# Will this change to a Trainium2 kernel pass its check?

The kernel runs 3 model parts in a row (bertl, olmo1, exaone) on the 8 cores of one Trainium2 chip. It is written with Tile and Bass and kept as a source tree under src/, which a build step joins into one file. The check builds it, runs it in the instruction-level simulator with the race detector on, and compares the outputs with a reference. The source before the change passes.

## The change

~~~diff
--- a/src/bertl/plan.py
+++ b/src/bertl/plan.py
@@ -14,7 +14,7 @@
     rows += [("b_wo", 147 * KB, (P, 1024), BF, "start", "b_out")]
     for i, n in enumerate(SPREAD):
         rows += [(f"b_{n}A", (183 + i) * KB, (P, 512), BF, "b_attend", "b_close"), (f"b_{n}B", 15 * KB + 512 * i, (P, 256), BF, "b_attend", "o_out")]
-    rows += [("b_vecA", 3 * KB, (2, 6, 512), BF, "start", "b_close"), ("b_vecB", 9 * KB, (4, 6, 256), BF, "start", "o_out")]
+    rows += [("b_vecA", 3 * KB, (2, 6, 512), BF, "start", "b_close"), ("b_vecB", 12 * KB, (4, 6, 256), BF, "start", "o_out")]
     rows += [("b_xo", 189 * KB, (96, 1024), BF, "start", "b_out")]
     rows += [(f"b_b{n}", 192 * KB + 32 * i, (P, 4 if n == "up" else 1), F32, "start", "b_down") for i, n in enumerate(("q", "k", "up"))]
     rows += [("b_bv", 192 * KB + 256, (P, P), BF, "start", "b_attend")]
@@ -33,6 +33,6 @@
         width = 512 if n == "A" else 256
         rows += [(f"b_x1t{n}", at, (P, width), BF, "b_out", "b_up"), (f"b_xg{n}", to * KB, (P, 8, width), BF, "b_out", "b_down")]
     for i, n in enumerate((*pieces("A"), *pieces("B"))):
-        rows += [(f"b_{x}{n}", (at + 2 * i) * KB, (P, 1024), BF, "b_attend", "o_out" if n in pieces("B") else "b_close") for x, at in (("s", 69), ("g", 81))]
+        rows += [(f"b_{x}{n}", (at + 2 * i) * KB, (P, 1024), BF, "b_attend", last) for x, at, last in (("s", 69, "o_enter"), ("g", 81, "o_out" if n in pieces("B") else "b_close"))]
     return rows
 
--- a/src/common/softmax.py
+++ b/src/common/softmax.py
@@ -40,9 +40,10 @@
         nc.vector.wait_ge(self.exped.sem, 2 * u + 2)
         with nc.allow_low_precision(reason="operand of a matmul with the identity"):
             self.recip.up(nc.vector.reciprocal(self.inv[:, u, :], self.sm[:, u % 2, 2:4]))
-    def turn(self, u):
+    def turn(self, u, wait=True):
         nc, m = self.k.nc, self.width(u)
-        nc.tensor.wait_ge(self.exped.sem, 2 * u + 2)
+        if wait:
+            nc.tensor.wait_ge(self.exped.sem, 2 * u + 2)
         if u >= 2:
             nc.tensor.wait_ge(*self.copied_at(u - 2))
         bank = self.tbank[u % len(self.tbank)][:].bitcast(BF)
--- a/src/exaone/keys.py
+++ b/src/exaone/keys.py
@@ -1,9 +1,9 @@
 from src.common.base import BF, P
 from src.common.order import end
-def run(k, lo, hi):
+def run(k, lo, hi, by_act=False):
     nc, t = k.nc, k.t
     flipped, by_ve, by_ac, freed = k.pe[0], k.ve[0], k.ac[0], {}
-    banks = [k.bank[i] for i in (3, 0, 1, 2)]
+    banks = [k.bank[i] for i in (1, 2, 4, 0)]
     with k.section(f"e_keys{lo}") as ends:
         for u in range(lo, hi):
             bank = banks[u % 4][:].bitcast(BF)
@@ -14,7 +14,7 @@
                 ins = nc.tensor.transpose(bank[:, i * P : (i + 1) * P], src, t["ident"][:])
             made = flipped.up(ins)
             out = t[f"e_kT{u // 2}"][:, 2 * (u % 2) : 2 * (u % 2) + 2, :].rearrange("p b s -> p (b s)")
-            engine, copy, by = (nc.scalar, nc.scalar.copy, by_ac) if u % 2 else (nc.vector, nc.vector.tensor_copy, by_ve)
+            engine, copy, by = (nc.scalar, nc.scalar.copy, by_ac) if by_act or u % 2 else (nc.vector, nc.vector.tensor_copy, by_ve)
             engine.wait_ge(flipped.sem, made)
             freed[u] = by.sem, by.up(copy(out, bank))
             end(ends, by, t[f"e_kT{u // 2}"], banks[u % 4])
--- a/src/olmo1/attend.py
+++ b/src/olmo1/attend.py
@@ -12,7 +12,8 @@
         ins = nc.tensor.matmul(to[:, lo:m], t["ident"][:], t["causal"][:], start=False, stop=True)
     soft.scored.up(ins)
 def mix(k, soft, u, i, po, count):
-    k.nc.tensor.wait_ge(*soft.copied_at(u))
+    if soft:
+        k.nc.tensor.wait_ge(*soft.copied_at(u))
     for h in range(2):
         for j in range(i + 1):
             ins = k.nc.tensor.matmul(po[:, h, i % 2 * P : i % 2 * P + P], k.t["o_v"][:, j, h * P : (h + 1) * P], k.t["o_pT"][:, i % 2, h, j * P : (j + 1) * P], start=j == 0, stop=j == i, skip_group_check=True)
@@ -43,7 +44,6 @@
         nc.tensor.wait_ge(turned.sem, 6)
         score(k, soft, 0, 0)
         score(k, soft, 1, 1)
-        made.up(qkv.project(k, 1, 1, bank[5]))
         soft.turn(0)
         mix(k, soft, 0, 0, po, mixed)
         nc.tensor.wait_ge(*soft.copied_at(0))
@@ -55,9 +55,6 @@
                 ins = soft.spread(ro[:, h, u * P : (u + 1) * P], u, h)
         mixed.up(ins)
         mix(k, soft, 1, 1, po, mixed)
-        for v in range(2):
-            ins = qkv.values(k, 1, v, bank[7])
-        made.up(ins)
         for h in range(2):
             nc.vector.wait_ge(raw.sem, 3 + 2 * h)
             if h:
@@ -82,7 +79,7 @@
         soft.expo(1)
         nc.scalar.wait_ge(mixed.sem, 2)
         kept.up(nc.scalar.copy(t["o_r"][:], ro))
-        end(ends, made, t["o_ng"], *(t[f"o_raw{n}"] for n in "qkv"), t["swap"], bank[3], bank[5], bank[7])
+        end(ends, made, t["o_ng"], *(t[f"o_raw{n}"] for n in "qkv"), t["swap"], bank[3])
         end(ends, mixed, t["o_qk0"], t["o_qk1"], t["o_v"], t["o_p"], t["o_pT"], t["o_inv"], t["ident"], t["causal"])
         end(ends, soft.exped, *bank[0:2], t["o_sm"])
         end(ends, soft.copied, bank[4])
@@ -90,6 +87,14 @@
         end(ends, kept, bank[2])
         end(ends, turned, t["o_rope"], t["o_cst"])
         end(ends, scaled, t["o_mixT0"], t["o_r"], bank[6])
+def rest(k):
+    t, made = k.t, k.pe[3]
+    with k.section("o_rest") as ends:
+        made.up(qkv.project(k, 1, 1, k.bank[5]))
+        for v in range(2):
+            ins = qkv.values(k, 1, v, k.bank[7])
+        made.up(ins)
+        end(ends, made, t["o_ng"], *(t[f"o_raw{n}"] for n in "qkv"), k.bank[5], k.bank[7])
 def second(k):
     nc, t, bank = k.nc, k.t, k.bank
     made, raw, turned = k.pe[3], k.ac[3], k.ve[4]
@@ -107,38 +112,49 @@
         end(ends, made, t["swap"])
         end(ends, raw, t["o_v"], bank[7])
         end(ends, turned, t["o_rope"], t["o_cst"], t["o_qk0"], t["o_qk1"], bank[3], bank[5])
-def unit(k, i):
-    nc, t, bank = k.nc, k.t, k.bank
-    a, b, to = ((0, 1, 4), (3, 5, 7))[i - 2]
-    scores = [bank[j][:, 0 : (i + 1) * P].unsqueeze(1) for j in (a, b)]
-    last = i == 3
-    soft = Softmax(k, lambda u: (i + 1) * P, lambda u: scores, [bank[to]], t["o_p"], t["o_sm"], t["o_inv"][:, i - 2 : i - 1, :])
-    mixed, kept, scaled = k.pe[2], k.ac[1], k.ve[3]
-    po, ro = (bank[j][:].rearrange("p (h c) -> p h c", h=2) for j in (6, 2))
-    with k.section(f"o_unit{i}") as ends:
-        score(k, soft, 0, i)
-        soft.best(0)
-        soft.expo(0)
-        soft.inverse(0)
-        soft.turn(0)
-        copy(k, soft, 0, i)
-        if last:
-            nc.tensor.wait_ge(soft.recip.sem, 1)
-            for h in range(2):
-                for u in range(2):
-                    ins = k.nc.tensor.matmul(ro[:, h, u * P : (u + 1) * P], t["o_inv"][:, u, h : h + 1].to_broadcast([P, P]), t["ident"][:], start=True, stop=True, skip_group_check=True)
-            mixed.up(ins)
-            nc.scalar.wait_ge(mixed.sem, 1)
-            kept.up(nc.scalar.copy(t["o_r"][:], ro))
-            end(ends, kept, bank[2])
-        mix(k, soft, 0, i, po, mixed)
-        end(ends, mixed, t["o_qk0"], t["o_qk1"], t["o_v"], t["o_p"], t["o_pT"], t["ident"], t["causal"], *([t["o_inv"]] if last else [bank[6]]))
-        end(ends, soft.exped, bank[a], bank[b], t["o_sm"])
-        end(ends, soft.copied, bank[to])
-        end(ends, soft.recip, t["o_sm"], t["o_inv"])
-        if last:
-            nc.vector.wait_ge(kept.sem, 1)
-            nc.vector.wait_ge(mixed.sem, 2)
-            scale(k, 1, po, scaled)
-            end(ends, scaled, t["o_mixT1"], t["o_r"], bank[6])
+class Late:
+    def __init__(self, k, i):
+        self.k, self.i = k, i
+        self.a, self.b, self.to = ((0, 1, 4), (3, 5, 7))[i - 2]
+        scores = [k.bank[j][:, 0 : (i + 1) * P].unsqueeze(1) for j in (self.a, self.b)]
+        self.soft = Softmax(k, lambda u: (i + 1) * P, lambda u: scores, [k.bank[self.to]], k.t["o_p"], k.t["o_sm"], k.t["o_inv"][:, i - 2 : i - 1, :])
+        self.po, self.ro = (k.bank[j][:].rearrange("p (h c) -> p h c", h=2) for j in (6, 2))
+    def score(self):
+        k, t, soft = self.k, self.k.t, self.soft
+        with k.section(f"o_score{self.i}") as ends:
+            score(k, soft, 0, self.i)
+            soft.best(0)
+            soft.expo(0)
+            soft.inverse(0)
+            end(ends, soft.scored, t["o_qk0"], t["o_qk1"], t["ident"], t["causal"])
+            end(ends, soft.exped, k.bank[self.a], k.bank[self.b], t["o_p"], t["o_sm"])
+            end(ends, soft.recip, t["o_sm"], t["o_inv"])
+    def turn(self):
+        k, t, soft = self.k, self.k.t, self.soft
+        with k.section(f"o_turn{self.i}") as ends:
+            soft.turn(0, wait=False)
+            copy(k, soft, 0, self.i)
+            end(ends, soft.flipped, t["o_p"], t["ident"])
+            end(ends, soft.copied, t["o_pT"], k.bank[self.to])
+    def mix(self):
+        k, t, nc = self.k, self.k.t, self.k.nc
+        mixed, kept, scaled = k.pe[2], k.ac[1], k.ve[3]
+        last = self.i == 3
+        with k.section(f"o_mix{self.i}") as ends:
+            if last:
+                for h in range(2):
+                    for u in range(2):
+                        ins = nc.tensor.matmul(self.ro[:, h, u * P : (u + 1) * P], t["o_inv"][:, u, h : h + 1].to_broadcast([P, P]), t["ident"][:], start=True, stop=True, skip_group_check=True)
+                mixed.up(ins)
+                nc.scalar.wait_ge(mixed.sem, 1)
+                kept.up(nc.scalar.copy(t["o_r"][:], self.ro))
+                end(ends, kept, k.bank[2])
+                end(ends, mixed, t["o_inv"], t["ident"])
+            mix(k, None, 0, self.i, self.po, mixed)
+            end(ends, mixed, t["o_v"], t["o_pT"], k.bank[6])
+            if last:
+                nc.vector.wait_ge(kept.sem, 1)
+                nc.vector.wait_ge(mixed.sem, 2)
+                scale(k, 1, self.po, scaled)
+                end(ends, scaled, t["o_mixT1"], t["o_r"], k.bank[6])
 
--- a/src/olmo1/ffn.py
+++ b/src/olmo1/ffn.py
@@ -21,18 +21,18 @@
             acted.up(nc.scalar.activation(t["o_sgA"][:, j, :], k.bank[j % 4][:, 0:256], ACT.Silu))
         end(ends, made, *(t[f"o_wg{i}"] for i in range(8)), t["o_hgA"])
         end(ends, acted, t["o_sgA"], *(k.bank[j % 4] for j in range(lo, min(hi, lo + 4))))
-def ups(k, name):
+def ups(k, lo, hi):
     nc, t = k.nc, k.t
     made, done = k.pe[0], k.ve[0]
-    with k.section(f"o_ups{name}") as ends:
-        for j in range(8):
-            if j >= 4:
-                nc.tensor.wait_ge(done.sem, j - 3)
-            made.up(project(k, name, "u", j, k.bank[j % 4]))
-            nc.vector.wait_ge(made.sem, j + 1)
+    with k.section(f"o_ups{lo}") as ends:
+        for j in range(lo, hi):
+            if j >= lo + 4:
+                nc.tensor.wait_ge(done.sem, j - lo - 3)
+            made.up(project(k, "A", "u", j, k.bank[j % 4]))
+            nc.vector.wait_ge(made.sem, j - lo + 1)
             done.up(nc.vector.tensor_tensor(by_piece(t["o_hid"][:, j, :], 2), by_core(k.bank[j % 4][:, 0:256], 2), by_core(t["o_sgA"][:, j, :], 2), ALU.mult))
-        end(ends, made, t[f"o_hg{name}"], *(t[f"o_wu{i}"] for i in range(8)))
-        end(ends, done, t["o_sgA"], t["o_hid"], *k.bank[0:4])
+        end(ends, made, t["o_hgA"], *(t[f"o_wu{i}"] for i in range(8)))
+        end(ends, done, t["o_sgA"], t["o_hid"], *(k.bank[j % 4] for j in range(lo, min(hi, lo + 4))))
 def gate_up(k, name, lo, hi):
     nc, t = k.nc, k.t
     made = {"g": k.pe[0], "u": k.pe[1]}
--- a/src/olmo1/plan.py
+++ b/src/olmo1/plan.py
@@ -1,14 +1,14 @@
 from src.common.arena import KB
 from src.common.base import BF, F32, P
 def table():
-    rows = [(f"o_raw{n}", (131 + 8 * i) * KB, (P, 16, 256), BF, "b_up" if i else "b_out", "o_qkv") for i, n in enumerate("qkv")]
+    rows = [(f"o_raw{n}", at * KB, (P, 16, 256), BF, first, "o_qkv") for n, at, first in (("q", 155, "start"), ("k", 139, "b_up"), ("v", 147, "b_up"))]
     rows += [("o_fold", 163 * KB, (P, 4, 256), F32, "b_out", "b_down")]
-    rows += [(f"o_cs{i}", (12 + i) * KB, (P, 4, P), BF, "start", "o_enter") for i in range(2)]
-    rows += [("vec_a", 14 * KB, (P, 4, 4), BF, "start", "b_flip"), ("cols", 205 * KB + 512, (P, 16), F32, "b_flip", "b_down")]
+    rows += [(f"o_cs{i}", (9 + i) * KB, (P, 4, P), BF, "start", "o_enter") for i in range(2)]
+    rows += [("vec_a", 11 * KB, (P, 4, 4), BF, "start", "b_flip"), ("cols", 205 * KB + 512, (P, 16), F32, "b_flip", "b_down")]
     rows += [("o_cst", 194 * KB, (P, 2, 512), BF, "o_enter", "o_qkv")]
     rows += [("o_n0", 96 * KB, (P, 512), BF, "b_close", "o_enter"), ("o_nt", 97 * KB, (P, 512), BF, "b_close", "o_enter")]
     rows += [("o_ng", 175 * KB, (P, 8, 512), BF, "o_enter", "o_qkv")]
-    rows += [("o_rope", 3 * KB, (P, 4, 2, 256), BF, "o_qkv", "o_attend")]
+    rows += [("o_rope", 77 * KB, (P, 4, 2, 256), BF, "o_qkv", "o_attend")]
     rows += [(f"o_qk{h}", (188 + 2 * h) * KB, (P, 2, 512), BF, "o_qkv", "o_attend") for h in range(2)]
     rows += [("o_v", 192 * KB, (P, 4, 256), BF, "o_qkv", "o_attend")]
     rows += [("o_p", 184 * KB, (P, 2, 2, 512), BF, "o_attend", "o_attend"), ("o_pT", 163 * KB, (P, 2, 2, 512), BF, "o_attend", "o_attend")]
@@ -16,12 +16,12 @@
     rows += [("o_r", 201 * KB, (P, 2, 256), BF, "o_attend", "o_attend")]
     rows += [("o_sm", 205 * KB + 704, (P, 2, 4), F32, "o_attend", "o_attend"), ("o_inv", 205 * KB + 736, (P, 2, 2), BF, "o_attend", "o_attend")]
     rows += [("o_st0", 205 * KB + 768, (P, 12), F32, "b_close", "o_enter")]
-    rows += [("o_wo", 155 * KB, (P, 2, 2048), BF, "b_out", "o_out")]
-    for n, x, at in (("A", "s", (135, 139)), ("A", "g", (81, 85)), ("B", "s", (131, 151)), ("B", "g", (69, 73))):
+    rows += [("o_wo", 131 * KB, (P, 2, 2048), BF, "b_out", "o_out")]
+    for n, x, at in (("A", "s", (123, 127)), ("A", "g", (81, 85)), ("B", "s", (147, 151)), ("B", "g", (69, 73))):
         rows += [(f"o_{x}{n}{h}", at[h] * KB, (P, 2048), BF, "o_attend", "o_out") for h in range(2)]
     rows += [(f"o_wg{i}", (35 + 4 * i) * KB, (P, 2, 1024), BF, "o_qkv", "o_upB") for i in range(8)]
     rows += [(f"o_wu{i}", (67 + 4 * i) * KB, (P, 2, 1024), BF, "o_ffnA", "o_upB") for i in range(8)]
-    rows += [(f"o_wd{j}", (99 + 4 * j) * KB, (P, 2048), BF, "b_out", "o_downB") for j in range(8)]
+    rows += [(f"o_wd{j}", (99 + 4 * j) * KB, (P, 2048), BF, "o_out" if j < 6 else "o_ffnA", "o_downB") for j in range(8)]
     rows += [("o_gm", 183 * KB, (P, 512), BF, "o_attend", "o_out"), ("o_vec", 200 * KB, (4, 512), BF, "o_qkv", "o_out"), ("o_hid", 131 * KB, (P, 8, 256), BF, "o_ffnA", "o_downB")]
     rows += [("o_u", 196 * KB, (P, 512), F32, "o_out", "e_keys")]
     rows += [("o_sgA", 163 * KB, (P, 8, 256), BF, "o_ffnA", "o_ffnA")]
--- a/src/schedule.py
+++ b/src/schedule.py
@@ -31,7 +31,7 @@
     e_qkv.tables(k)
     b_loads.hidden(k, gate=(k.pe[2], 3))
     b_loads.own(k)
-    e_loads.past(k, "k", 0, 2)
+    o_loads.projections(k, "q")
     bridge(k, 7, 14)
     b_flip.run(k)
     out, got = ({n: [t[f"b_{x}{p}"] for p in pieces(n)] for n in "AB"} for x in "sg")
@@ -44,8 +44,7 @@
         o_tables.columns(k)
         b_out.spread(k, ("g_a", "b_a"))
         b_out.residual(k)
-        o_loads.projections(k, "q", gate=(k.pe[0], 1))
-        bridge(k, 5, 4)
+        bridge(k, 5, 8)
         b_out.add(k, "A")
         b_out.norm(k, "A", A)
         b_out.add(k, "B")
@@ -58,7 +57,6 @@
     o_fold.run(k, "q")
     bridge(k, 3, 6)
     o_loads.projections(k, "kv", gate=(k.pe[1], 1))
-    o_loads.output(k)
     with meeting(k, [*got["A"], *got["B"], t["o_ng"]], sems=4) as m:
         b_ffn.up(k, "A")
         for i in (0, 2):
@@ -66,8 +64,7 @@
             scatter(m, i // 2, got["A"][i : i + 2], out["A"][i : i + 2])
         b_ffn.up(k, "B")
         o_fold.run(k, "k")
-        e_loads.past(k, "k", 2, 4, gate=(k.pe[3], 1))
-        o_loads.hidden(k, "g", (0, 1))
+        o_loads.output(k, gate=(k.pe[3], 1))
         b_close.run(k, "A")
         b_ffn.down(k, "B", 0, 1)
         o_enter.norm(k)
@@ -78,47 +75,60 @@
     o_fold.run(k, "v")
     o_tables.run(k)
     o_enter.residual(k)
-    bridge(k, 7, 16)
+    bridge(k, 7, 24)
 def olmo1(k):
     t = k.t
     o_loads.gain(k)
-    o_loads.hidden(k, "g", range(2, 8), gate=(k.pe[3], 1))
+    e_loads.past(k, "k", 0, 4, gate=(k.pe[3], 1))
+    o_loads.hidden(k, "g", range(6))
     out, got = ({n: [t[f"o_{x}{n}{h}"] for h in range(2)] for n in "AB"} for x in "sg")
+    late = {i: o_attend.Late(k, i) for i in (2, 3)}
     with meeting(k, [*got["A"], *got["B"], t["o_hgA"]], sems=3) as m:
         o_attend.first(k)
         o_out.project(k, "A")
         scatter(m, 0, got["A"], out["A"])
+        o_attend.rest(k)
+        e_keys.run(k, 0, 2)
         o_attend.second(k)
-        o_attend.unit(k, 2)
+        e_keys.run(k, 2, 4)
+        late[2].score()
         o_out.spread(k)
-        o_loads.down(k, 0, 2, gate=(k.pe[1], 1))
+        o_loads.hidden(k, "g", (6, 7), gate=(k.pe[1], 1))
+        o_loads.down(k, 0, 1)
         o_out.add(k, "A")
         o_out.norm(k, "A")
         o_out.flip(k, "A")
         gather(m, 2, t["o_hgA"][:], t["o_htA"][:])
-        o_attend.unit(k, 3)
+        late[2].turn()
+        b_close.run(k, "B")
+        e_keys.run(k, 4, 6)
+        late[2].mix()
+        e_keys.run(k, 6, 8)
+        late[3].score()
+        o_ffn.gates(k, 0, 1)
+        late[3].turn()
+        o_ffn.gates(k, 1, 2)
+        late[3].mix()
+        o_ffn.gates(k, 2, 3)
         o_out.project(k, "B")
         scatter(m, 1, got["B"], out["B"])
     y0 = {n: k.nc.dram_tensor(f"y0{n}", [8, 128, g.width], BF) for n, g in GROUPS}
-    b_close.run(k, "B")
-    e_keys.run(k, 0, 8)
+    o_ffn.gates(k, 3, 7)
     e_attend.clear(k)
-    o_ffn.gates(k, 0, 3)
     o_out.add(k, "B")
     o_loads.hidden(k, "u", range(8))
-    o_loads.down(k, 2, 8)
+    o_loads.down(k, 1, 8)
     e_loads.queries(k)
     e_loads.past(k, "v", 0, 4)
     with meeting(k, [t["o_hgB"], *y0.values()]) as m:
-        o_ffn.gates(k, 3, 4)
+        o_ffn.gates(k, 7, 8)
         o_out.norm(k, "B")
-        o_ffn.gates(k, 4, 6)
+        o_ffn.ups(k, 0, 2)
         o_out.flip(k, "B")
-        o_ffn.gates(k, 6, 8)
         gather(m, 0, t["o_hgB"][:], t["o_htB"][:])
         for i, n in enumerate("AB"):
             gather(m, 1 + i, y0[n][:, :, :], t[f"b_y0{n}"][:])
-    o_ffn.ups(k, "A")
+        o_ffn.ups(k, 2, 8)
     store_y0(k, y0)
 def shares_of(k, name):
     return ([[k.t[f"o_d{x}{name}{h}{i}"] for h in range(2)] for i in range(3)] for x in "sg")
~~~

## Review

The diff moves tiles in two plan files, splits the late attention units into stages, and drops one wait before the transposes. The first question is how src/schedule.py orders the phases before the change and which sections stand next to each other.

~~~text
$ cat -n src/schedule.py | sed -n '1,80p'
1	from src.bertl import attend as b_attend, close as b_close, ffn as b_ffn, flip as b_flip, loads as b_loads, out as b_out
2	from src.bertl import plan as b_plan
3	from src.bertl.config import A, B, GROUPS, pieces
4	from src.common import consts
5	from src.common.base import BF
6	from src.common.exchange import gather, gather_rows, meeting, scatter
7	from src.common.first import Stores
8	from src.common.warm import bridge
9	from src.exaone import attend as e_attend, ffn as e_ffn, keys as e_keys, loads as e_loads, out as e_out
10	from src.exaone import plan as e_plan, qkv as e_qkv
11	from src.olmo1 import attend as o_attend, close as o_close, enter as o_enter, ffn as o_ffn, fold as o_fold, loads as o_loads, out as o_out
12	from src.olmo1 import plan as o_plan, qkv as o_qkv, tables as o_tables
13	from src.olmo1.config import PARTS
14	LIFE = ["start", "b_flip", "b_qkv", "b_attend", "b_out", "b_up", "b_down", "b_close", "o_enter", "o_qkv", "o_attend", "o_out", "e_keys"]
15	LIFE += ["o_ffnA", "o_closeA", "e_qkv", "e_attend", "e_flip", "e_mix", "e_out", "e_norm", "e_ffn", "e_close", "o_upB", "o_downB", "o_closeB", "end"]
16	def place(k, arena):
17	    for table in (consts.table("start", "end"), b_plan.table(), o_plan.table(), e_plan.table()):
18	        arena.place(table, LIFE)
19	def run(k):
20	    bertl(k)
21	    olmo1(k)
22	    group_b(k)
23	def bertl(k):
24	    t = k.t
25	    b_loads.first(k)
26	    k.stores = Stores(k)
27	    consts.make(k.nc, t)
28	    b_loads.vectors(k)
29	    o_loads.first(k)
30	    e_loads.first(k)
31	    e_qkv.tables(k)
32	    b_loads.hidden(k, gate=(k.pe[2], 3))
33	    b_loads.own(k)
34	    e_loads.past(k, "k", 0, 2)
35	    bridge(k, 7, 14)
36	    b_flip.run(k)
37	    out, got = ({n: [t[f"b_{x}{p}"] for p in pieces(n)] for n in "AB"} for x in "sg")
38	    with meeting(k, [*got["A"], *got["B"], t["b_xgA"], t["b_xgB"]], sems=4) as m:
39	        b_attend.run(k)
40	        b_out.project(k, "A")
41	        scatter(m, 0, got["A"], out["A"])
42	        b_out.project(k, "B")
43	        scatter(m, 1, got["B"], out["B"])
44	        o_tables.columns(k)
45	        b_out.spread(k, ("g_a", "b_a"))
46	        b_out.residual(k)
47	        o_loads.projections(k, "q", gate=(k.pe[0], 1))
48	        bridge(k, 5, 4)
49	        b_out.add(k, "A")
50	        b_out.norm(k, "A", A)
51	        b_out.add(k, "B")
52	        b_out.flip(k, "A", A)
53	        gather(m, 2, t["b_xgA"][:], t["b_x1tA"][:])
54	        b_out.norm(k, "B", B)
55	        b_out.flip(k, "B", B)
56	        gather(m, 3, t["b_xgB"][:], t["b_x1tB"][:])
57	    b_out.spread(k, ("g_m", "b_m"))
58	    o_fold.run(k, "q")
59	    bridge(k, 3, 6)
60	    o_loads.projections(k, "kv", gate=(k.pe[1], 1))
61	    o_loads.output(k)
62	    with meeting(k, [*got["A"], *got["B"], t["o_ng"]], sems=4) as m:
63	        b_ffn.up(k, "A")
64	        for i in (0, 2):
65	            b_ffn.down(k, "A", i, i + 2)
66	            scatter(m, i // 2, got["A"][i : i + 2], out["A"][i : i + 2])
67	        b_ffn.up(k, "B")
68	        o_fold.run(k, "k")
69	        e_loads.past(k, "k", 2, 4, gate=(k.pe[3], 1))
70	        o_loads.hidden(k, "g", (0, 1))
71	        b_close.run(k, "A")
72	        b_ffn.down(k, "B", 0, 1)
73	        o_enter.norm(k)
74	        b_ffn.down(k, "B", 1, 2)
75	        o_enter.flip(k)
76	        gather(m, 3, t["o_ng"][:], t["o_nt"][:])
77	        scatter(m, 2, got["B"], out["B"])
78	    o_fold.run(k, "v")
79	    o_tables.run(k)
80	    o_enter.residual(k)
~~~

The lines show LIFE at 14-15 and the calls of bertl, where b_close A runs in the second meeting. The diff names src/common/order.py as the home of end. The next question is how a section frees, waits and clears counts.

~~~text
$ cat -n src/common/order.py | sed -n '1,50p'
1	from contextlib import contextmanager
2	class Count:
3	    def __init__(self, tc, name):
4	        self.sem, self.n, self.past = tc.alloc_semaphore(name), 0, 0
5	    def up(self, ins, by=1):
6	        ins.then_inc(self.sem, by)
7	        self.n += by
8	        return self.n
9	class Kit:
10	    def __init__(self, tc, ins, outs):
11	        self.tc, self.nc, self.ins, self.outs = tc, tc.nc, ins, outs
12	        for name, n in (("pe", 4), ("ac", 4), ("ve", 5), ("po", 3)):
13	            setattr(self, name, [Count(tc, f"{name}{i}") for i in range(n)])
14	        self.counts = [*self.pe, *self.ac, *self.ve, *self.po]
15	        self.t = {}
16	    @contextmanager
17	    def section(self, name):
18	        for c in self.counts:
19	            c.past, c.n = c.past + c.n, 0
20	        ends, done = [], {}
21	        with self.tc.tile_critical(name=name, done=done):
22	            yield ends
23	            for c in self.counts:
24	                if c.n:
25	                    done[c.sem, c.n] = []
26	            for c, n, tensors in ends:
27	                done.setdefault((c.sem, n), []).extend(x[:] for x in tensors)
28	def end(ends, count, *tensors, at=None):
29	    ends.append((count, count.n if at is None else at, tensors))
30	def after(engine, count):
31	    engine.wait_ge(count.sem, count.n)
~~~

This reads how src/common/arena.py places overlapping rows.

~~~text
$ cat -n src/common/arena.py | sed -n '1,30p'
1	from src.common.base import BF, F32, P
2	KB = 1024
3	SIZE = 207 * KB
4	class Arena:
5	    def __init__(self, k, stack):
6	        self.k, nc = k, k.nc
7	        stack.enter_context(nc.sbuf_tensor("arena", [P, SIZE // 4], F32))
8	        self.base, self.placed = nc.sbuf_base - SIZE, []
9	        k.bank = [nc.alloc_psum_tensor(f"bank{i}", [P, 512], F32) for i in range(8)]
10	    def place(self, table, life):
11	        for name, at, shape, dtype, first, last in table:
12	            size = (2 if dtype == BF else 4) * _product(shape[1:])
13	            a, b = life.index(first), life.index(last)
14	            assert at % 32 == 0 and at + size <= SIZE and a <= b, name
15	            for other, lo, hi, c, d in self.placed:
16	                assert at >= hi or at + size <= lo or a > d or b < c, f"{name} meets {other}"
17	            self.placed.append((name, at, at + size, a, b))
18	            self.k.t[name] = self.k.nc.alloc_sbuf_tensor_at(name, list(shape), dtype, offset=self.base + at)
19	def _product(shape):
20	    n = 1
21	    for s in shape:
22	        n *= s
23	    return n
~~~

The split units reuse the softmax object across sections; this reads the counts in src/common/softmax.py and asks what each wait value refers to.

~~~text
$ cat -n src/common/softmax.py | sed -n '1,75p'
1	from src.common.base import ACT, ALU, BF, P, X
2	class Softmax:
3	    def __init__(self, k, width, scores, tbank, p, sm, inv, by_act=()):
4	        self.k, self.width, self.scores, self.tbank, self.p, self.sm, self.inv = k, width, scores, tbank, p, sm, inv
5	        self.max_at = {}
6	        self.scored, self.flipped = k.pe[0:2]
7	        self.maxed, self.recip, self.copied = k.ve[0:3]
8	        self.exped, self.copied_act = k.ac[0], k.ac[2]
9	        self.by_act = by_act
10	    def copied_at(self, u):
11	        n = sum(v in self.by_act for v in range(u + 1))
12	        return (self.copied_act.sem, n) if u in self.by_act else (self.copied.sem, u + 1 - n)
13	    def head(self, u, h):
14	        xs = self.scores(u)
15	        return xs[h % len(xs)][:, h // len(xs), :]
16	    def room(self, u):
17	        if u >= 2:
18	            self.k.nc.tensor.wait_ge(self.exped.sem, 2 * u - 2)
19	    def best(self, u):
20	        nc, h = self.k.nc, 0
21	        nc.vector.wait_ge(self.scored.sem, u + 1)
22	        if u >= 2:
23	            nc.vector.wait_ge(self.exped.sem, 2 * u - 2)
24	        for x in self.scores(u):
25	            n = x.shape[1]
26	            at = self.maxed.up(nc.vector.tensor_reduce(self.sm[:, u % 2, h : h + n], x, X, ALU.max, negate=True))
27	            self.max_at |= {(u, h + i): at for i in range(n)}
28	            h += n
29	    def expo(self, u):
30	        nc, m = self.k.nc, self.width(u)
31	        if u >= 2:
32	            nc.scalar.wait_ge(self.flipped.sem, u - 1)
33	            nc.scalar.wait_ge(self.recip.sem, u - 1)
34	        for h in range(2):
35	            nc.scalar.wait_ge(self.maxed.sem, self.max_at[u, h])
36	            sums = self.sm[:, u % 2, 2 + h : 3 + h]
37	            self.exped.up(nc.scalar.activation(self.p[:, u % 2, h, 0:m], self.head(u, h), ACT.Exp, bias=self.sm[:, u % 2, h : h + 1], scale=1.0, accum_out=sums))
38	    def inverse(self, u):
39	        nc = self.k.nc
40	        nc.vector.wait_ge(self.exped.sem, 2 * u + 2)
41	        with nc.allow_low_precision(reason="operand of a matmul with the identity"):
42	            self.recip.up(nc.vector.reciprocal(self.inv[:, u, :], self.sm[:, u % 2, 2:4]))
43	    def turn(self, u):
44	        nc, m = self.k.nc, self.width(u)
45	        nc.tensor.wait_ge(self.exped.sem, 2 * u + 2)
46	        if u >= 2:
47	            nc.tensor.wait_ge(*self.copied_at(u - 2))
48	        bank = self.tbank[u % len(self.tbank)][:].bitcast(BF)
49	        for h in range(2):
50	            for j in range(0, m, P):
51	                ins = nc.tensor.transpose(bank[:, h * m + j : h * m + j + P], self.p[:, u % 2, h, j : j + P], self.k.t["ident"][:])
52	        self.flipped.up(ins)
53	    def copy(self, u, out):
54	        nc, m = self.k.nc, self.width(u)
55	        src = self.tbank[u % len(self.tbank)][:].bitcast(BF)[:, 0 : 2 * m].rearrange("p (h j c) -> p h j c", h=2, c=P)
56	        if u in self.by_act:
57	            nc.scalar.wait_ge(self.flipped.sem, u + 1)
58	            self.copied_act.up(nc.scalar.copy(out, src))
59	        else:
60	            nc.vector.wait_ge(self.flipped.sem, u + 1)
61	            self.copied.up(nc.vector.tensor_copy(out, src))
62	    def spread(self, out, u, h):
63	        lhs = self.inv[:, u, h : h + 1].to_broadcast([P, out.shape[0]])
64	        return self.k.nc.tensor.matmul(out, lhs, self.k.t["ident"][:], start=True, stop=True, skip_group_check=True)
~~~

The diff moves rows in two plans; this reads the whole of src/olmo1/plan.py to ask which byte ranges are live in which phases.

~~~text
$ cat -n src/olmo1/plan.py | sed -n '1,60p'
1	from src.common.arena import KB
2	from src.common.base import BF, F32, P
3	def table():
4	    rows = [(f"o_raw{n}", (131 + 8 * i) * KB, (P, 16, 256), BF, "b_up" if i else "b_out", "o_qkv") for i, n in enumerate("qkv")]
5	    rows += [("o_fold", 163 * KB, (P, 4, 256), F32, "b_out", "b_down")]
6	    rows += [(f"o_cs{i}", (12 + i) * KB, (P, 4, P), BF, "start", "o_enter") for i in range(2)]
7	    rows += [("vec_a", 14 * KB, (P, 4, 4), BF, "start", "b_flip"), ("cols", 205 * KB + 512, (P, 16), F32, "b_flip", "b_down")]
8	    rows += [("o_cst", 194 * KB, (P, 2, 512), BF, "o_enter", "o_qkv")]
9	    rows += [("o_n0", 96 * KB, (P, 512), BF, "b_close", "o_enter"), ("o_nt", 97 * KB, (P, 512), BF, "b_close", "o_enter")]
10	    rows += [("o_ng", 175 * KB, (P, 8, 512), BF, "o_enter", "o_qkv")]
11	    rows += [("o_rope", 3 * KB, (P, 4, 2, 256), BF, "o_qkv", "o_attend")]
12	    rows += [(f"o_qk{h}", (188 + 2 * h) * KB, (P, 2, 512), BF, "o_qkv", "o_attend") for h in range(2)]
13	    rows += [("o_v", 192 * KB, (P, 4, 256), BF, "o_qkv", "o_attend")]
14	    rows += [("o_p", 184 * KB, (P, 2, 2, 512), BF, "o_attend", "o_attend"), ("o_pT", 163 * KB, (P, 2, 2, 512), BF, "o_attend", "o_attend")]
15	    rows += [(f"o_mixT{i}", (198 + i) * KB, (P, 2, 256), BF, "o_attend", "o_out") for i in range(2)]
16	    rows += [("o_r", 201 * KB, (P, 2, 256), BF, "o_attend", "o_attend")]
17	    rows += [("o_sm", 205 * KB + 704, (P, 2, 4), F32, "o_attend", "o_attend"), ("o_inv", 205 * KB + 736, (P, 2, 2), BF, "o_attend", "o_attend")]
18	    rows += [("o_st0", 205 * KB + 768, (P, 12), F32, "b_close", "o_enter")]
19	    rows += [("o_wo", 155 * KB, (P, 2, 2048), BF, "b_out", "o_out")]
20	    for n, x, at in (("A", "s", (135, 139)), ("A", "g", (81, 85)), ("B", "s", (131, 151)), ("B", "g", (69, 73))):
21	        rows += [(f"o_{x}{n}{h}", at[h] * KB, (P, 2048), BF, "o_attend", "o_out") for h in range(2)]
22	    rows += [(f"o_wg{i}", (35 + 4 * i) * KB, (P, 2, 1024), BF, "o_qkv", "o_upB") for i in range(8)]
23	    rows += [(f"o_wu{i}", (67 + 4 * i) * KB, (P, 2, 1024), BF, "o_ffnA", "o_upB") for i in range(8)]
24	    rows += [(f"o_wd{j}", (99 + 4 * j) * KB, (P, 2048), BF, "b_out", "o_downB") for j in range(8)]
25	    rows += [("o_gm", 183 * KB, (P, 512), BF, "o_attend", "o_out"), ("o_vec", 200 * KB, (4, 512), BF, "o_qkv", "o_out"), ("o_hid", 131 * KB, (P, 8, 256), BF, "o_ffnA", "o_downB")]
26	    rows += [("o_u", 196 * KB, (P, 512), F32, "o_out", "e_keys")]
27	    rows += [("o_sgA", 163 * KB, (P, 8, 256), BF, "o_ffnA", "o_ffnA")]
28	    rows += [("o_sg", 163 * KB, (P, 2, 256), BF, "o_closeA", "o_upB")]
29	    for i, n in enumerate("AB"):
30	        rows += [
31	            (f"o_yd{n}", (202 + i) * KB, (P, 512), BF, "o_enter", "o_out"),
32	            (f"o_x1{n}", (175 + 2 * i) * KB, (P, 512), F32, "o_out", "o_close" + n),
33	            (f"o_h2{n}", (179 + i) * KB, (P, 512), BF, "o_out", "o_ffnA"),
34	            (f"o_ht{n}", (181 + i) * KB, (P, 512), BF, "o_out", "o_ffnA"),
35	            (f"o_hg{n}", (184 if i else 167) * KB, (P, 8, 512), BF, "e_keys" if i else "o_out", "o_upB" if i else "o_ffnA"),
36	            (f"o_st{n}", 205 * KB + 832 + 64 * i, (P, 12), F32, "o_out", "o_out"),
37	        ]
38	    rows += [("o_y1A", 164 * KB, (P, 512), BF, "o_closeA", "end"), ("o_allA", 51 * KB, (P, 8, 512), BF, "o_downB", "end")]
39	    for i in range(3):
40	        rows += [(f"o_allB{i}", (59 + 8 * i) * KB, (P, 8, 512), BF, "o_downB", "end"), (f"o_y1B{i}", (83 + i) * KB, (P, 512), BF, "o_downB", "end")]
41	        for n, first, last in (("A", "o_ffnA", "o_closeA"), ("B", "o_downB", "o_closeB")):
42	            rows += [(f"o_d{x}{n}{h}{i}", (base + 4 * h + (0, 2, 3)[i]) * KB, (P, 512 if i else 1024), BF, first, last) for x, base in (("s", 135), ("g", 143)) for h in range(2)]
43	    return rows
~~~

The question is which tiles of src/bertl/plan.py overlap 9-15 KB, 69-93 KB, 123-163 KB and until when.

~~~text
$ cat -n src/bertl/plan.py | sed -n '1,45p'
1	from src.bertl.config import GROUPS, SPREAD, pieces
2	from src.common.arena import KB
3	from src.common.base import BF, F32, P
4	def table():
5	    rows = [(f"b_x{i}", (99 + 2 * i) * KB, (P, 1024), BF, "start", "b_flip") for i in range(6)]
6	    rows += [(f"b_xt{b}", (111 + 6 * b) * KB, (P, 8, 384), BF, "b_flip", "b_attend") for b in range(2)]
7	    rows += [(f"b_w{n}", (123 + 2 * i) * KB, (P, 8, P), BF, "start", "b_attend") for i, n in enumerate("qkv")]
8	    for b in range(2):
9	        rows += [(f"b_{n}t{b}", 129 * KB + 768 * (2 * i + b), (P, 384), BF, "b_qkv", "b_attend") for i, n in enumerate("qk")]
10	        rows += [(f"b_v{b}", 132 * KB + 768 * b, (P, 3, P), BF, "b_qkv", "b_attend")]
11	        rows += [(f"b_r{b}", 145 * KB + 512 + 768 * b, (P, 384), BF, "b_attend", "b_attend")]
12	        rows += [(f"b_pT{b}", 136 * KB + 512 + 4608 * b, (P, 2, 3, 384), BF, "b_attend", "b_attend")]
13	    rows += [("b_p", 133 * KB + 512, (P, 2, 2, 384), BF, "b_attend", "b_attend"), ("b_sm", 192 * KB + 512, (P, 2, 4), F32, "b_attend", "b_attend"), ("b_inv", 192 * KB + 544, (P, 6, 2), BF, "b_attend", "b_attend")]
14	    rows += [("b_wo", 147 * KB, (P, 1024), BF, "start", "b_out")]
15	    for i, n in enumerate(SPREAD):
16	        rows += [(f"b_{n}A", (183 + i) * KB, (P, 512), BF, "b_attend", "b_close"), (f"b_{n}B", 15 * KB + 512 * i, (P, 256), BF, "b_attend", "o_out")]
17	    rows += [("b_vecA", 3 * KB, (2, 6, 512), BF, "start", "b_close"), ("b_vecB", 9 * KB, (4, 6, 256), BF, "start", "o_out")]
18	    rows += [("b_xo", 189 * KB, (96, 1024), BF, "start", "b_out")]
19	    rows += [(f"b_b{n}", 192 * KB + 32 * i, (P, 4 if n == "up" else 1), F32, "start", "b_down") for i, n in enumerate(("q", "k", "up"))]
20	    rows += [("b_bv", 192 * KB + 256, (P, P), BF, "start", "b_attend")]
21	    rows += [("b_mixT", 199 * KB + 512, (P, 6, P), BF, "b_attend", "b_out")]
22	    rows += [("b_wup", 35 * KB, (P, 8, 512), BF, "start", "b_down"), ("b_wdn", 43 * KB, (P, 4, 1024), BF, "start", "o_enter")]
23	    for n, g in GROUPS:
24	        a = n == "A"
25	        rows += [
26	            (f"b_z{n}", (195 if a else 17) * KB, (P, g.width), F32, "b_out", "b_close" if a else "o_out"),
27	            (f"b_hid{n}", (63 if a else 67) * KB, (P, 4, 8 * g.tok), BF, "b_up", "b_down" if a else "o_enter"),
28	            (f"b_x1{n}", 93 * KB + (0 if a else 1024), (P, g.width), BF, "b_out", "o_out"),
29	            (f"b_st{n}", 98 * KB + (0 if a else 64), (P, 12), F32, "b_out", "o_out"),
30	            (f"b_y0{n}", 204 * KB + (0 if a else 1024), (P, g.width), BF, "b_close", "o_out"),
31	        ]
32	    for n, at, to in (("A", 94 * KB + 512, 51), ("B", 95 * KB + 512, 59)):
33	        width = 512 if n == "A" else 256
34	        rows += [(f"b_x1t{n}", at, (P, width), BF, "b_out", "b_up"), (f"b_xg{n}", to * KB, (P, 8, width), BF, "b_out", "b_down")]
35	    for i, n in enumerate((*pieces("A"), *pieces("B"))):
36	        rows += [(f"b_{x}{n}", (at + 2 * i) * KB, (P, 1024), BF, "b_attend", "o_out" if n in pieces("B") else "b_close") for x, at in (("s", 69), ("g", 81))]
37	    return rows
~~~

The cached keys of the third model are loaded at another time by the diff; this reads src/exaone/plan.py to ask where e_kp and e_kT lie and from which phase.

~~~text
$ cat -n src/exaone/plan.py | sed -n '1,60p'
1	from src.common.arena import KB
2	from src.common.base import BF, F32, P
3	def table():
4	    rows = [("e_g", 2048, (P, 64), BF, "start", "b_flip"), ("e_cs", 2176, (P, 2, 32), BF, "start", "b_flip"), ("e_tab", 206 * KB + 512, (P, 2, 64), F32, "start", "e_qkv")]
5	    rows += [(f"e_kp{i}", (19 + 4 * i) * KB, (P, 4, 8, 64), BF, "b_up", "e_keys") for i in range(4)]
6	    rows += [(f"e_kT{i}", (3 + 4 * i) * KB, (P, 4, 512), BF, "e_keys", "e_attend") for i in range(4)]
7	    rows += [(f"e_vp{i}", (19 + 4 * i) * KB, (P, 4, 8, 64), BF, "o_ffnA", "e_mix") for i in range(4)]
8	    rows += [(f"e_w{n}", at * KB, (P, 16, m), BF, "o_ffnA", "e_qkv") for n, at, m in (("q", 151, 256), ("k", 159, 64), ("v", 161, 64))]
9	    rows += [(f"e_wo{i}", (192 + 4 * i) * KB, (P, 2048), BF, "o_ffnA", "e_out") for i in range(2)]
10	    rows += [("e_wg", 135 * KB, (P, 16, 512), BF, "e_qkv", "e_ffn"), *((f"e_wu{i}", (151 + 4 * i if i < 3 else 19) * KB, (P, 4, 512), BF, "e_attend" if i < 3 else "e_out", "e_ffn") for i in range(4))]
11	    rows += [(f"e_wd{i}", (3 + 4 * i) * KB, (P, 2048), BF, "e_flip", "e_close") for i in range(4)]
12	    rows += [("e_xr", 167 * KB, (P, 4, 512), BF, "o_closeA", "e_qkv"), ("e_parts0", 171 * KB, (P, 4, 512), BF, "o_closeA", "e_norm"), ("e_parts1", 167 * KB, (P, 4, 512), BF, "e_ffn", "e_close")]
13	    rows += [("e_x1", 175 * KB, (P, 512), F32, "e_qkv", "e_close"), ("e_y", 179 * KB, (P, 512), F32, "e_out", "e_close"), ("e_part", 181 * KB, (P, 512), BF, "e_out", "e_close")]
14	    rows += [(f"e_g{n}", (182 + i) * KB, (P, 512), BF, "o_closeA", "e_close") for i, n in enumerate("am")]
15	    rows += [("e_qb", 200 * KB, (P, 16, 32), BF, "o_ffnA", "e_attend"), ("e_xT", 201 * KB, (P, 17, 16), BF, "o_ffnA", "e_qkv")]
16	    rows += [("e_mT", 201 * KB + 544, (P, 2, 32), BF, "o_ffnA", "e_out"), ("e_hid", 201 * KB + 672, (P, 4, 32), BF, "o_ffnA", "e_close")]
17	    rows += [("e_kn", 201 * KB + 928, (P, 16), BF, "e_attend", "e_attend"), ("e_rs", 201 * KB + 960, (P, 2), F32, "e_qkv", "e_qkv")]
18	    rows += [("e_u", 202 * KB, (P, 2, 64), F32, "e_qkv", "e_qkv"), ("e_v", 202 * KB + 512, (P, 2, 64), F32, "e_qkv", "e_qkv"), ("e_qd", 203 * KB, (P, 2, 2, 64), BF, "e_qkv", "e_attend")]
19	    rows += [("e_vn", 203 * KB + 512, (16, 64), BF, "e_qkv", "e_mix"), ("e_sm", 203 * KB + 640, (P, 8), F32, "e_attend", "e_mix"), ("e_pnm", 203 * KB + 672, (P, 16), BF, "e_attend", "e_flip")]
20	    rows += [("e_pn", 203 * KB + 704, (16, P), BF, "e_flip", "e_mix"), *((f"e_p{i}", (204 - 39 * i) * KB, (P, 4, P), BF, "e_attend", "e_flip") for i in range(2))]
21	    rows += [("e_pT", 179 * KB, (P, 2, 4, P), BF, "e_flip", "e_mix"), ("e_m", 181 * KB, (P, 256), BF, "e_mix", "e_mix")]
22	    rows += [("e_xb", 165 * KB, (P, 512), BF, "e_out", "e_close"), ("e_x1h", 166 * KB, (P, 256), BF, "e_norm", "e_ffn")]
23	    rows += [("e_sg", 166 * KB + 512, (P, 4, 16), BF, "e_ffn", "e_ffn"), ("e_ss", 166 * KB + 640, (P, 2), F32, "e_out", "e_close")]
24	    return rows
~~~

The listings showed: sections keep counts relative and the arena asserts that rows on shared bytes do not overlap in LIFE; o_rope now lies at 77 KB, o_sgA shares 163 KB with o_pT. Hazards are the dropped exped wait in turn, stage order of the banks, and gates inside the meeting. Where do docs describe tile_critical and its done argument?

~~~text
$ grep -rnE critical docs
(library or docs, not printed)
~~~

The close of group B moves between late turn and late mix; this asks which banks and tiles src/bertl/close.py touches.

~~~text
$ cat -n src/bertl/close.py | sed -n '1,50p'
1	from src.bertl.config import EPS, VECTORS, group, pieces
2	from src.common import rows, shares, vectors
3	from src.common.order import after, end
4	def run(k, name):
5	    nc, t, g = k.nc, k.t, group(name)
6	    ve, pe = k.ve[3], k.pe[3]
7	    bank, sbank = (k.bank[i] for i in ((0, 1) if name == "A" else (3, 4)))
8	    z, y0, tmp = (t[f"b_{n}{name}"] for n in ("z", "y0", "st"))
9	    got = [t[f"b_g{p}"] for p in pieces(name)]
10	    with k.section(f"b_close{name}") as ends:
11	        nc.tensor.matmul(bank[:, 0 : g.width], t["ident"][:], t[f"b_x1{name}"][:], start=True, stop=False, skip_group_check=True)
12	        vectors.add(k, bank, t[f"b_vec{name}"][:, VECTORS.index("b_down"), :], g.parts, g.width)
13	        pe.up(shares.add(k, bank, g.tok, range(g.parts), g.width, got, begun=True)[1])
14	        after(nc.vector, pe)
15	        rowz = bank[:, 0 : g.width]
16	        mean, rstd = rows.stats(k, rowz, g, tmp[:], sbank, EPS)
17	        rows.apply(k, y0[:], rowz, mean, rstd, t[f"b_g_m{name}"][:], t[f"b_b_m{name}"][:], z[:])
18	        end(ends, ve, z, y0, tmp, bank, sbank, t[f"b_g_m{name}"], t[f"b_b_m{name}"], t["eps5"])
19	        end(ends, pe, *got, t["ident"], t["sel16"], t[g.mean], t[f"b_x1{name}"], t[f"b_vec{name}"], t[f"sel{g.parts}"])
20	        end(ends, k.po[2], t["half"])
~~~

Keys are now run in four sections on banks 1, 2, 4 and 0; this asks which waits src/exaone/keys.py has within a section.

~~~text
$ cat -n src/exaone/keys.py | sed -n '1,30p'
1	from src.common.base import BF, P
2	from src.common.order import end
3	def run(k, lo, hi):
4	    nc, t = k.nc, k.t
5	    flipped, by_ve, by_ac, freed = k.pe[0], k.ve[0], k.ac[0], {}
6	    banks = [k.bank[i] for i in (3, 0, 1, 2)]
7	    with k.section(f"e_keys{lo}") as ends:
8	        for u in range(lo, hi):
9	            bank = banks[u % 4][:].bitcast(BF)
10	            if u >= lo + 4:
11	                nc.tensor.wait_ge(*freed[u - 4])
12	            for i in range(8):
13	                src = t[f"e_kp{u // 2}"][:, 2 * (u % 2) + i // 4, 2 * (i % 4) : 2 * (i % 4) + 2, :].rearrange("p c e -> p (c e)")
14	                ins = nc.tensor.transpose(bank[:, i * P : (i + 1) * P], src, t["ident"][:])
15	            made = flipped.up(ins)
16	            out = t[f"e_kT{u // 2}"][:, 2 * (u % 2) : 2 * (u % 2) + 2, :].rearrange("p b s -> p (b s)")
17	            engine, copy, by = (nc.scalar, nc.scalar.copy, by_ac) if u % 2 else (nc.vector, nc.vector.tensor_copy, by_ve)
18	            engine.wait_ge(flipped.sem, made)
19	            freed[u] = by.sem, by.up(copy(out, bank))
20	            end(ends, by, t[f"e_kT{u // 2}"], banks[u % 4])
21	            end(ends, flipped, t[f"e_kp{u // 2}"])
22	        end(ends, flipped, t["ident"])
~~~

Gates are now called in slices 0-1, 1-2, 2-3, 3-7 and 7-8; this asks how src/olmo1/ffn.py waits and ends for these ranges.

~~~text
$ cat -n src/olmo1/ffn.py | sed -n '1,70p'
1	from src.common import shares
2	from src.common.base import ACT, ALU, P
3	from src.common.order import after, end
4	from src.common.shares import by_core, by_piece
5	from src.olmo1.config import PARTS
6	TILES = [(4 * q + b, b * P + q * 32) for b in range(4) for q in range(4)]
7	def project(k, name, n, j, bank):
8	    for i, (kt, at) in enumerate(TILES):
9	        w = k.t[f"o_w{n}{kt // 2}"][:, kt % 2, j * P : (j + 1) * P]
10	        ins = k.nc.tensor.matmul(bank[:, 0:256], w, k.t[f"o_hg{name}"][:, :, at : at + 32], start=i == 0, stop=i == 15)
11	    return ins
12	def gates(k, lo, hi):
13	    nc, t = k.nc, k.t
14	    made, acted = k.pe[0], k.ac[0]
15	    with k.section(f"o_gates{lo}") as ends:
16	        for j in range(lo, hi):
17	            if j >= lo + 4:
18	                nc.tensor.wait_ge(acted.sem, j - lo - 3)
19	            made.up(project(k, "A", "g", j, k.bank[j % 4]))
20	            nc.scalar.wait_ge(made.sem, j - lo + 1)
21	            acted.up(nc.scalar.activation(t["o_sgA"][:, j, :], k.bank[j % 4][:, 0:256], ACT.Silu))
22	        end(ends, made, *(t[f"o_wg{i}"] for i in range(8)), t["o_hgA"])
23	        end(ends, acted, t["o_sgA"], *(k.bank[j % 4] for j in range(lo, min(hi, lo + 4))))
24	def ups(k, name):
25	    nc, t = k.nc, k.t
26	    made, done = k.pe[0], k.ve[0]
27	    with k.section(f"o_ups{name}") as ends:
28	        for j in range(8):
29	            if j >= 4:
30	                nc.tensor.wait_ge(done.sem, j - 3)
31	            made.up(project(k, name, "u", j, k.bank[j % 4]))
32	            nc.vector.wait_ge(made.sem, j + 1)
33	            done.up(nc.vector.tensor_tensor(by_piece(t["o_hid"][:, j, :], 2), by_core(k.bank[j % 4][:, 0:256], 2), by_core(t["o_sgA"][:, j, :], 2), ALU.mult))
34	        end(ends, made, t[f"o_hg{name}"], *(t[f"o_wu{i}"] for i in range(8)))
35	        end(ends, done, t["o_sgA"], t["o_hid"], *k.bank[0:4])
36	def gate_up(k, name, lo, hi):
37	    nc, t = k.nc, k.t
38	    made = {"g": k.pe[0], "u": k.pe[1]}
39	    acted, done = k.ac[0], k.ve[0]
40	    hid, sg = t["o_hid"], t["o_sg"]
41	    with k.section(f"o_up{name}{lo}") as ends:
42	        used = set()
43	        for u in range(lo, hi):
44	            j, n = u // 2, "gu"[u % 2]
45	            bank, free = k.bank[u % 4], (acted, done)[u % 2]
46	            if u - 4 >= lo:
47	                nc.tensor.wait_ge(free.sem, free.n - 1)
48	            made[n].up(project(k, name, n, j, bank))
49	            used.add((n, u % 4))
50	            if n == "g":
51	                after(nc.scalar, made["g"])
52	                if u - 3 >= lo:
53	                    nc.scalar.wait_ge(done.sem, done.n - 1)
54	                acted.up(nc.scalar.activation(sg[:, j % 2, :], bank[:, 0:256], ACT.Silu))
55	            else:
56	                after(nc.vector, made["u"])
57	                if u > lo:
58	                    after(nc.vector, acted)
59	                done.up(nc.vector.tensor_tensor(by_piece(hid[:, j, :], 2), by_core(bank[:, 0:256], 2), by_core(sg[:, j % 2, :], 2), ALU.mult))
60	        last = made["gu"[(hi - 1) % 2]]
61	        end(ends, last, t[f"o_hg{name}"])
62	        for n in {n for n, _ in used}:
63	            end(ends, made[n], *(t[f"o_w{n}{i}"] for i in range(8)))
64	            end(ends, acted if n == "g" else done, sg, *(k.bank[b] for m, b in used if m == n))
65	        if done.n:
66	            end(ends, done, hid)
67	def down(k, name, part):
68	    t, jobs = k.t, []
69	    for q in PARTS[part]:
70	        at = 512 * (q - PARTS[part][0])
~~~

The lines put close B at banks 3 and 4. Does a done section with a dropped inner wait still wait at entry per engine?

~~~text
$ cat -n docs/trainium-docs/programming-models/02-tile.md | sed -n '114,180p'
(library or docs, not printed)
~~~

02-tile.md 147-161 showed three things about done=. Where later work depends on what a body did with a listed tile, Tile holds that work back until the tile's value is reached, or all its values if several keys list it. Values are counted from the entry of the section. Two tensors that alloc_sbuf_tensor_at put on shared bytes under different names are aliases, and Tile orders accesses to them in ordinary code and at the entry and exit of a body, but not between the instructions inside it. The constants table and e_attend.clear were not opened. Does the changed kernel pass?

## Verdict

1. The change moves tiles, splits units 2 and 3 into score, turn and mix, moves close B and keys among them, and retimes loads.
2. turn(wait=False): softmax.py 45 guarded the transposes. Now score lists o_p at exped, and 02-tile.md 147-161 says Tile makes the later body wait. Closed.
3. Keys: kT0 and kT1 cover 3-11 KB, b_vecB lies at 12-15 KB, and kT2 and kT3 are written after close B (close.py 12, 17). Closed.
4. o_rope at 77-81 KB meets b_sB pieces; these are aliases, so its writes wait for the send. o_gB ends at 77 KB. Closed by the same rule.
5. Banks: rest fills 5 and 7, keys use 1, 2, 4, 0, close B 3 and 4, gates 0 to 2, so bank 6 holds unit 2 until unit 3. Closed.
6. Heaviest: o_sgA and o_pT both start at 163 KB. Gates 0 and 1 write 163-164 KB; unit 3 uses slot 1 at 165-167 KB, and slot 0 was consumed by late[2].mix. Closed.
7. Open, weighed small: the constants table and exaone clear were not read.

Forecast: passes.

## The check

~~~text
tile_stack_bertl_olmo1_exaone.py: 41 modules, 1759 lines
Relative error of output 0 in the simulator: 3.572e-03
Relative error of output 1 in the simulator: 6.363e-03
Relative error of output 2 in the simulator: 9.200e-03
1 passed
~~~

## What the pass rests on

The check passed with three output errors below one percent, which agrees with the forecast. By 02-tile.md 153, later code that depends on a done section's use of a listed tile waits for the value at which it is listed. Does the value at which o_score lists o_p hold the transposes of o_turn back, or does some other order cover them?

Late.turn calls soft.turn with wait=False, so no wait of the kernel's own in its body holds PE until ACT has written the exponentials. The guard is the end entry of Late.score that lists o_p at soft.exped. With o_p listed at soft.scored, a count that PE itself raises before the exponentials, this entry makes PE wait for none of the exponentials. In unit 3 one section of gate matmuls lies between score and turn and does not read o_p, so the transposes and the ACT writes of o_p are likely unordered.

~~~diff
--- a/src/olmo1/attend.py
+++ b/src/olmo1/attend.py
@@ -126,8 +126,8 @@
             soft.best(0)
             soft.expo(0)
             soft.inverse(0)
-            end(ends, soft.scored, t["o_qk0"], t["o_qk1"], t["ident"], t["causal"])
-            end(ends, soft.exped, k.bank[self.a], k.bank[self.b], t["o_p"], t["o_sm"])
+            end(ends, soft.scored, t["o_qk0"], t["o_qk1"], t["ident"], t["causal"], t["o_p"])
+            end(ends, soft.exped, k.bank[self.a], k.bank[self.b], t["o_sm"])
             end(ends, soft.recip, t["o_sm"], t["o_inv"])
     def turn(self):
         k, t, soft = self.k, self.k.t, self.soft
~~~

Likely a data race: the kernel should build, and the simulator's race detector should report a RaceCondition on o_p between the ACT exponentials of o_score3 and the PE transposes of o_turn3.

~~~text
tile_stack_bertl_olmo1_exaone.py: 41 modules, 1759 lines
E   concourse.bass_interp.WorkerRaceCondition: Worker process crashed during simulation: 1 (exit code 1), 2 (exit code 1), 3 (exit code 1), 4 (exit code 1), 5 (exit code 1), 6 (exit code 1), 7 (exit code 1), 8 (exit code 1)
E   Worker 1 raised bass_rust.RaceCondition: Single-core race (core 0)
E   READ(timed_kernel/o_p_193) without proper synchronization with prior op WRITE(timed_kernel/o_p_193) which is Activation instruction #107, but this READ is only synchronized with Activation instructions through #106.
E   Prior Instruction I-2373 : ACT Activation wait:S[pe0]>=29 out=[dt.bfloat16@timed_kernel/o_p_193_set:[[2048, 128], [1, 512]], dt.float32@timed_kernel/o_sm_198_set+2:[[8, 128], [1, 1]]] in=[dt.float32@bank3_set:[[512, 128], [1, 512]], dt.float32@timed_kernel/o_sm_198_set:[[8, 128], [1, 1]], 1, 0] func=ActivationFunctionType.Exp  update:S[ac0]++1 layer=timed_kernel
E   Current Instruction I-2406 :  PE Matmult wait:S[pe1]>=12 out=[dt.bfloat16@bank7_set:[[1024, 128], [1, 128]]] in=[dt.bfloat16@timed_kernel/ident_94_set:[[128, 128], [1, 128]], dt.bfloat16@timed_kernel/o_p_193_set:[[2048, 128], [1, 128]]] start_tensor_calc=True stop_tensor_calc=True is_transpose=True tile_size=(128, 128) tile_position=(0, 0)  layer=timed_kernel
E   Prior WRITE AP: PhysicalAccessPattern(ap=[[2048, 128], [1, 512]], offset=0, dtype=dt.bfloat16, dynamic_ap_info=None, memref='timed_kernel/o_p_193', memsetref='timed_kernel/o_p_193_set', shape_register=None, bass_ap=None)
E   Current READ AP: PhysicalAccessPattern(ap=[[2048, 128], [1, 128]], offset=0, dtype=dt.bfloat16, dynamic_ap_info=None, memref='timed_kernel/o_p_193', memsetref='timed_kernel/o_p_193_set', shape_register=None, bass_ap=None)
E   Shadow view of prior WRITE:459
E   Shadow view of current READ:1028
E   Prior Instruction Traceback:
E     File "test_sim_stack_bertl_olmo1_exaone.py", line 1161, in test_tile_stack_bertl_olmo1_exaone
E       _rtest()
E     File "test_sim_stack_bertl_olmo1_exaone.py", line 867, in test_tile_stack_bertl_olmo1_exaone
E       _ret = tile_stack_bertl_olmo1_exaone_kernel(tc, ins, outs)
E     File "src/main.py:22, in tile_stack_bertl_olmo1_exaone_kernel
E       schedule__run(k)
E     File "src/schedule.py:21, in schedule__run
E       schedule__olmo1(k)
E     File "src/schedule.py:107, in schedule__olmo1
E       late[3].score()
E     File "src/olmo1/attend.py:127, in score
E       soft.expo(0)
E     File "src/common/softmax.py:37, in expo
E       self.exped.up(nc.scalar.activation(self.p[:, u % 2, h, 0:m], self.head(u, h), common_base__ACT.Exp, bias=self.sm[:, u % 2, h : h + 1], scale=1.0, accum_out=sums))
E   Current Instruction Traceback:
E     File "test_sim_stack_bertl_olmo1_exaone.py", line 1161, in test_tile_stack_bertl_olmo1_exaone
E       _rtest()
E     File "test_sim_stack_bertl_olmo1_exaone.py", line 867, in test_tile_stack_bertl_olmo1_exaone
E       _ret = tile_stack_bertl_olmo1_exaone_kernel(tc, ins, outs)
E     File "src/main.py:22, in tile_stack_bertl_olmo1_exaone_kernel
E       schedule__run(k)
E     File "src/schedule.py:21, in schedule__run
E       schedule__olmo1(k)
E     File "src/schedule.py:109, in schedule__olmo1
E       late[3].turn()
E     File "src/olmo1/attend.py:135, in turn
E       soft.turn(0, wait=False)
E     File "src/common/softmax.py:52, in turn
E       ins = nc.tensor.transpose(bank[:, h * m + j : h * m + j + common_base__P], self.p[:, u % 2, h, j : j + common_base__P], self.k.t["ident"][:])
E   caused by RuntimeError: in instruction I-2406: OpDebugInfo(OpDebugInfoData { op_name: None, tensorizer_id: None, filename: Some("tile_stack_bertl_olmo1_exaone.py"), lineno: Some(363), bass_funcname: Some("common_softmax__Softmax.turn"), kernel_name: Some("test_tile_stack_bertl_olmo1_exaone:timed_kernel"), 
E   (The other workers' errors are in this exception's `raised`, and on stderr.)
1 failed
~~~

## Why

In src/olmo1/attend.py, Late.turn calls soft.turn with wait=False, so soft.turn itself no longer waits on soft.exped before PE transposes o_p. Late.score lists o_p at soft.exped, which ACT raises with each exponential, and the changed kernel passed. The break moved only that listing to soft.scored, which PE raises. The kernel built, and the detector reported a RaceCondition between an ACT exponential's write of o_p in late[3].score and a PE transpose's read in late[3].turn. The runs do not isolate unit 2, nor the moved tiles, banks and loads. In these runs and the source before the change, the transposes of o_p held when ordered behind soft.exped, by a wait in the body or by the listed value, and those of unit 3 raced with neither.

Read before the verdict: src/schedule.py:1-80, src/common/order.py:1-50, src/common/arena.py:1-30, src/common/softmax.py:1-75, src/olmo1/plan.py:1-60, src/bertl/plan.py:1-45, src/exaone/plan.py:1-60, src/bertl/close.py:1-50, src/exaone/keys.py:1-30, src/olmo1/ffn.py:1-70, docs/trainium-docs/programming-models/02-tile.md:114-180.
